# Will this change to a Trainium2 kernel pass its check?

The kernel runs 3 model parts in a row (vith, stable3, phimoe) on the 8 cores of one Trainium2 chip. It is written with Tile and Bass and kept as a source tree under src/, which a build step joins into one file. The check builds it, runs it in the instruction-level simulator with the race detector on, and compares the outputs with a reference. The source before the change passes.

## The change

~~~diff
--- a/src/common/consts.py
+++ b/src/common/consts.py
@@ -11,9 +11,6 @@
         nc.vector.memset(self.filler[:], 0.0)
         self.ones = pool.tile([P, P], BF16, name="ones")
         nc.gpsimd.memset(self.ones[:], 1.0)
-        self.row0 = pool.tile([P, P], BF16, name="row0")
-        nc.gpsimd.memset(self.row0[:], 0.0)
-        nc.gpsimd.memset(self.row0[0:1, :], 1.0)
         self.power = pool.tile([P, 1], F32, name="power")
         nc.gpsimd.memset(self.power[:], -0.5)
         self.mask_q = self._mask(cx, "mask_q", -1, 1)
--- a/src/common/exchange.py
+++ b/src/common/exchange.py
@@ -1,4 +1,4 @@
-from src.common.base import EVERYONE
+from src.common.base import EVERYONE, ROWS
 class Round:
     def __init__(self, cx, bufs, name):
         self.bufs = bufs
@@ -6,13 +6,17 @@
         self.block = cx.tc.collective(replica_groups=EVERYONE, shared_outs=outs, sems=len(outs), stream=name)
         self.cc = self.block.__enter__()
         self.sems = dict(zip(bufs, self.cc.sems))
-    def push(self, name, in_, out=None, **form):
-        inc = self.cc.remote_dma_broadcast_einops(self.bufs[name] if out is None else out, in_, remote_sem=self.sems[name], **form)
+    def _push(self, name, moves, form, pattern, sizes):
+        inc = 0
+        for out, in_ in moves:
+            inc += self.cc.remote_dma_broadcast_einops(out, in_, remote_sem=self.sems[name], sizes=sizes, **{form: pattern})
         self.cc.wait_inc(self.sems[name], inc, acquire=[self.bufs[name]])
-    def gather(self, name, in_, pattern, out=None, **sizes):
-        self.push(name, in_, out, repeat=pattern, sizes=sizes)
-    def deal(self, name, part, blocks, width):
-        self.push(name, part, rearrange="R (S j) (u c) -> S (u j) R c", sizes=dict(u=blocks, c=width))
+    def gather(self, name, moves, pattern, **sizes):
+        self._push(name, moves, "repeat", pattern, sizes)
+    def deal(self, name, part, rows, width):
+        buf = self.bufs[name]
+        moves = [(buf[b * rows : (b + 1) * rows], part[:, :, b * width : (b + 1) * width]) for b in range(buf.shape[0] // rows)]
+        self._push(name, moves, "rearrange", "R (S j) t c -> S (t j) R c", dict(c=width, t=rows // ROWS))
     def close(self):
         self.block.__exit__(None, None, None)
 
--- a/src/common/rows.py
+++ b/src/common/rows.py
@@ -1,28 +1,24 @@
-from src.common.base import ALU, BF16, F32, P, ROWS, spans
+from src.common.base import ALU, BF16, F32, P, spans
 class Blocks:
-    def __init__(self, cx, blocks, name):
+    def __init__(self, cx, blocks, rows, name):
         nc = cx.nc
-        self.n, tiles = blocks, P // (blocks * ROWS)
-        n = tiles * ROWS
-        e = cx.keep.tile([n, tiles, blocks, ROWS], BF16, name=f"{name}_e")
-        src = cx.c.ident[:n, :n].rearrange("p (t j) -> p t j", j=ROWS)
+        self.n, self.rows, self.all = blocks, rows, blocks * rows
+        e = cx.work.tile([rows, blocks, rows], BF16, name=f"{name}_e", tag="setup_e", bufs=1)
         for b in range(blocks):
-            nc.vector.tensor_copy(out=e[:, :, b, :], in_=src)
+            nc.vector.tensor_copy(out=e[:, b, :], in_=cx.c.ident[:rows, :rows])
         ps = cx.ps_m.tile([P, 512], F32, name="mm", tag="mm")
-        flat = e[:].rearrange("p t b j -> p (t b j)")
-        nc.tensor.matmul(ps[:, :P], flat, flat, start=True, stop=True)
-        self.avg = cx.keep.tile([P, P], F32, name=f"{name}_avg")
-        nc.vector.tensor_scalar(out=self.avg[:], in0=ps[:, :P], scalar1=1.0 / blocks, scalar2=None, op0=ALU.mult)
-        sel = cx.keep.tile([blocks, tiles, blocks, ROWS], BF16, name=f"{name}_sel")
-        one = cx.c.ident[:blocks, :blocks].unsqueeze(2).to_broadcast([blocks, blocks, ROWS])
-        for t in range(tiles):
-            nc.vector.tensor_copy(out=sel[:, t, :, :], in_=one)
-        self.sel = sel[:].rearrange("b t c j -> b (t c j)")
+        flat = e[:].rearrange("p b r -> p (b r)")
+        nc.tensor.matmul(ps[: self.all, : self.all], flat, flat, start=True, stop=True)
+        self.avg = cx.keep.tile([self.all, self.all], F32, name=f"{name}_avg")
+        nc.vector.tensor_scalar(out=self.avg[:], in0=ps[: self.all, : self.all], scalar1=1.0 / blocks, scalar2=None, op0=ALU.mult)
+        sel = cx.keep.tile([blocks, blocks, rows], BF16, name=f"{name}_sel")
+        nc.vector.tensor_copy(out=sel[:], in_=cx.c.ident[:blocks, :blocks].unsqueeze(2).to_broadcast([blocks, blocks, rows]))
+        self.sel = sel[:].rearrange("b c r -> b (c r)")
     def spread(self, cx, vec, out, width):
         for a, b in spans(width):
             ps = cx.ps_t.tile([P, 512], F32, name="tp", tag="tp")
-            cx.nc.tensor.matmul(ps[:, : b - a], self.sel, vec[:, a:b], start=True, stop=True)
-            cx.nc.scalar.copy(out=out[:, a:b], in_=ps[:, : b - a])
+            cx.nc.tensor.matmul(ps[: self.all, : b - a], self.sel, vec[:, a:b], start=True, stop=True)
+            cx.nc.scalar.copy(out=out[: self.all, a:b], in_=ps[: self.all, : b - a])
 def summed(cx, ps, got, rows, a, b, extra, moved=()):
     nc = cx.nc
     terms = [(m, x, c, d) for m, x, c, d in moved]
@@ -31,8 +27,8 @@
         terms.append((one[:rows, :rows], t, 0, b - a))
     for i, (m, x, c, d) in enumerate(terms):
         nc.tensor.matmul(ps[:rows, c:d], m, x, start=i == 0, stop=i == len(terms) - 1)
-def row_stats(cx, pieces, rows, blocks, eps, name):
-    nc, pool = cx.nc, cx.work
+def row_stats(cx, pieces, blocks, eps, name):
+    nc, pool, rows = cx.nc, cx.work, blocks.all
     st = pool.tile([P, 4, 6], F32, name=f"{name}_st", tag="ln_st")
     for i, x in enumerate(pieces):
         nc.vector.bn_stats(out=st[:rows, i, :], in_=x)
@@ -41,7 +37,7 @@
     nc.vector.scalar_tensor_tensor(out=mv[:rows, 1:2], in0=mv[:rows, 0:1], scalar=mv[:rows, 0:1], in1=mv[:rows, 1:2], op0=ALU.mult, op1=ALU.add)
     yield
     ps = cx.ps_t.tile([P, 512], F32, name="tp", tag="tp")
-    nc.tensor.matmul(ps[:rows, :2], blocks.avg[:rows, :rows], mv[:rows, :], start=True, stop=True)
+    nc.tensor.matmul(ps[:rows, :2], blocks.avg[:], mv[:rows, :], start=True, stop=True)
     all_ = pool.tile([P, 2], F32, name=f"{name}_all", tag="ln_all")
     nc.vector.tensor_scalar(out=all_[:rows, :], in0=ps[:rows, :2], scalar1=0.0, scalar2=None, op0=ALU.add)
     rs = pool.tile([P, 1], F32, name=f"{name}_rs", tag="ln_rs", bufs=3)
@@ -60,36 +56,30 @@
         at = c.stop
     nc.vector.scalar_tensor_tensor(out=h[:rows, :width], in0=t[:rows, :width], scalar=rs[:rows, 0:1], in1=bias[:rows, :width], op0=ALU.mult, op1=ALU.add)
     return h
-def turned(cx, h, rows, blocks, width, out):
-    nc = cx.nc
-    nb = width // P
-    tiles = rows // (blocks * ROWS)
+def turned(cx, h, blocks, width, out):
+    nc, nb, n = cx.nc, width // P, blocks.rows
     ps = cx.ps_t.tile([P, 8, P], BF16, name="tp", tag="tp")
     for i in range(nb):
-        nc.tensor.transpose(out=ps[:, i, :rows], in_=h[:rows, i * P : (i + 1) * P], identity=cx.c.ident[:rows, :rows])
-    for b in range(blocks):
-        src = ps[:, :nb, :rows].rearrange("p i (t b j) -> p b i t j", t=tiles, b=blocks)[:, b]
-        dst = out[:, b * nb : (b + 1) * nb, :].rearrange("p i (t j) -> p i t j", t=tiles)
-        (nc.vector.tensor_copy if b % 2 else nc.scalar.copy)(out=dst, in_=src)
+        nc.tensor.transpose(out=ps[:, i, : blocks.all], in_=h[: blocks.all, i * P : (i + 1) * P], identity=cx.c.ident[: blocks.all, : blocks.all])
+    for b in range(blocks.n):
+        (nc.vector.tensor_copy if b % 2 else nc.scalar.copy)(out=out[:, b * nb : (b + 1) * nb, :], in_=ps[:, :nb, b * n : (b + 1) * n])
 class Picks:
-    def __init__(self, cx, pairs, few, many, name):
-        nc = cx.nc
-        tiles = P // (many * ROWS)
-        n = tiles * ROWS
-        src = cx.c.ident[:n, :n].rearrange("p (t j) -> p t j", j=ROWS)
+    def __init__(self, cx, pairs, few, pitch, many, name):
+        nc, n = cx.nc, P // many
+        src = cx.c.ident[:n, :n]
         side = []
-        for blocks in (few, many):
-            e = cx.work.tile([n, blocks, tiles, blocks, ROWS], BF16, name=f"{name}_{blocks}", tag=f"{name}_{blocks}", bufs=1)
-            nc.gpsimd.memset(e[:], 0.0)
+        for blocks, step in ((few, pitch), (many, n)):
+            e = cx.work.tile([n, blocks, blocks, step], BF16, name=f"{name}_{blocks}", tag=f"setup_{blocks}", bufs=1)
+            nc.vector.memset(e[:], 0.0)
             for b in range(blocks):
-                nc.gpsimd.tensor_copy(out=e[:, b, :, b, :], in_=src)
+                nc.vector.tensor_copy(out=e[:, b, b, :n], in_=src)
             side.append(e)
-        self.rows = tiles * few * ROWS
+        self.rows = few * pitch
         self.m = cx.arena.tile(name)
         self.at = {p: i for i, p in enumerate(pairs)}
         for p, i in self.at.items():
             ps = cx.ps_t.tile([P, 512], F32, name="tp", tag="tp")
-            l, r = (side[x][:, p[x]].rearrange("p t b j -> p (t b j)") for x in range(2))
+            l, r = (side[x][:, p[x]].rearrange("p b r -> p (b r)") for x in range(2))
             nc.tensor.matmul(ps[: self.rows, :P], l, r, start=True, stop=True)
             nc.vector.tensor_copy(out=self.m[: self.rows, i, :], in_=ps[: self.rows, :P])
     def __getitem__(self, pair):
--- a/src/main.py
+++ b/src/main.py
@@ -1,6 +1,6 @@
 from src.common.base import ALL_AXES
 from src.schedule import Program
-ROWS_SPLIT = ("vith_w_o", "vith_w_down", "stable3_w_o")
+ROWS_SPLIT = ("vith_w_down", "stable3_w_o")
 COLS_SPLIT = ("vith_w_q", "vith_w_k", "vith_w_v", "vith_w_up", "stable3_w_q", "stable3_w_k", "stable3_w_v", "phimoe_gates")
 VECS_SPLIT = ("vith_b_q", "vith_b_k", "vith_b_v", "vith_b_up")
 EXPERTS_SPLIT = ("phimoe_w_gate", "phimoe_w_up", "phimoe_w_down")
--- a/src/memory.py
+++ b/src/memory.py
@@ -2,18 +2,19 @@
 LIMIT = 154 * 1024
 END = 16
 PLAN = {f"v_x{t}": ((P, 1280), BF16, 0, 0) for t in range(6)}
-PLAN |= {f"v_{n}": ((P, 640), BF16, 0, 4) for n in ("g_m", "b_m")}
+PLAN |= {f"v_{n}{g}": ((P, 640), BF16, 0, 4) for n in ("g_m", "b_m") for g in "AB"}
 PLAN |= {f"p_{n}{x}": ((P, 16, 448), BF16, 12 if x else 8, END) for n in ("gate", "up") for x in range(2)}
 PLAN |= {
     "v_raw": ((P, 3, 10, 160), BF16, 0, 0),
     "v_wqkv": ((P, 3, 10, 160), BF16, 0, 0),
     "v_bias": ((P, 3, 160), BF16, 0, 0),
     "s_bias": ((P, 3, 320), BF16, 2, 11),
+    "s_b32": ((P, 20, 32), BF16, 2, 3),
     "mixT0": ((P, 3, P), BF16, 0, 13),
     "mixT1": ((P, 3, P), BF16, 0, 13),
     "v_qkT": ((P, 4, 768), BF16, 0, 1),
     "v_v": ((P, 6, 2, 81), BF16, 0, 1),
-    "v_wo": ((P, 2, 1280), BF16, 0, 1),
+    "v_wo": ((P, 10, 1280), BF16, 0, 4),
     "v_up": ((P, 10, 640), BF16, 0, 7),
     "v_down": ((P, 5, 1280), BF16, 0, 7),
     "s_w": ((P, 3, 10, 320), BF16, 1, 11),
@@ -21,7 +22,8 @@
     "s_wo": ((P, 3, 2560), BF16, 5, 13),
     "s_qkT": ((P, 8, 512), BF16, 7, 13),
     "s_v": ((P, 4, 4, 81), BF16, 7, 13),
-    "s_pick": ((64, 8, P), BF16, 0, 15),
+    "s_pickA": ((64, 8, P), BF16, 0, 13),
+    "s_pickB": ((P, 8, P), BF16, 0, 15),
     "p_g_m": ((P, 512), BF16, 8, 13),
     "p_b_m": ((P, 512), BF16, 8, 13),
     "p_gspread": ((P, 3, 2, P), BF16, 8, 15),
@@ -36,13 +38,13 @@
 for g, n, own, rows, mlp, end, deal, over in (("A", 2, 64, 2, 4, 4, 4, 6), ("B", 4, 128, 4, 5, 7, 7, 9)):
     PLAN |= {
         f"v_own{g}": ((own, 640), BF16, 0, rows),
-        f"v_part{g}": ((P, n, 1280), BF16, 1, rows),
-        f"v_goto{g}": ((own, 8, 640), BF16, 0, rows),
+        f"v_mix{g}": ((P, n, 2, 80), BF16, 1, rows),
+        f"v_goto{g}": ((own // 2, 8, 160), BF16, 0, rows),
         f"v_x1{g}": ((own, 640), F32, rows, over),
         f"v_h{g}": ((P, 10, n * 16), BF16, rows, mlp),
         f"v_hT{g}": ((P, 8, 10, n * 16), BF16, 0, end),
         f"v_hid{g}": ((P, 5, n, P), BF16, mlp, end),
-        f"v_part2{g}": ((P, n, 1280), BF16, mlp, end + 1),
+        f"v_part{g}": ((P, n, 1280), BF16, mlp, end + 1),
         f"v_gotm{g}": ((own, 8, 640), BF16, 0 if g == "A" else 5, over),
         f"v_y{g}": ((own, 640), BF16, over, END),
     }
--- a/src/phimoe/rows.py
+++ b/src/phimoe/rows.py
@@ -2,7 +2,7 @@
 from src.common.base import F32, P
 from src.phimoe import config as C
 def norm(cx, y1, acc, t, avg):
-    for stats in rows.row_stats(cx, [acc], P, avg, C.EPS, "p_m"):
+    for stats in rows.row_stats(cx, [acc], avg, C.EPS, "p_m"):
         if not stats:
             yield
     yield rows.scaled(cx, [y1[:]], *stats, P, t["g_m"], t["b_m"], C.BLOCK, "p_m")
--- a/src/schedule.py
+++ b/src/schedule.py
@@ -19,7 +19,7 @@
         self.A = cx.arena = Arena(cx, PLAN, LIMIT)
         self.stream = Stream(cx)
         self.x1, self.y0 = {}, {}
-        self.y1, self.part, self.buf, self.round = {}, {}, {}, None
+        self.y1, self.buf, self.round = {}, {}, None
     def start(self):
         cx, A = self.cx, self.A
         xs = [A.tile(f"v_x{t}") for t in range(V.TILES)]
@@ -29,8 +29,10 @@
         cx.pid_rows = bass.ds(cx.nc.sync.partition_id() * ROWS, ROWS)
         self.own = {g: v_weights.own_rows(cx, g) for g in V.GROUPS}
         self.vh = Heads(cx, "v", V.HEADS, V.TILES, V.SCALE, False)
-        self.avg2, self.avg4 = Blocks(cx, 2, "avg2"), Blocks(cx, 4, "avg4")
-        self.picks = Picks(cx, list(dict.fromkeys((p[0], p[1]) for p in S.PIECES + S.TAILS)), 2, 4, "s_pick")
+        self.blocks = {g: Blocks(cx, V.BLOCKS, n, f"v_{g}") for g, n in V.ROWS_OF.items()}
+        self.blocks4 = Blocks(cx, S.BLOCKS, P // S.BLOCKS, "s")
+        pairs = list(dict.fromkeys((p[0], p[1]) for p in S.PIECES + S.TAILS))
+        self.picks = {g: Picks(cx, pairs, V.BLOCKS, n, S.BLOCKS, f"s_pick{g}") for g, n in V.ROWS_OF.items()}
         self.turn = Turned(cx)
         self.open("v_gotoA", "v_gotoB", "v_hTA", "v_hTB", "v_gotmA")
         warm(cx, 24)
@@ -42,32 +44,33 @@
         for n in names:
             self.buf[n] = self.cx.dram(f"{n}_all", [CORES, *OUT[n]], BF16) if n in OUT else self.A.tile(n)
         self.round = Round(self.cx, {n: self.buf[n][tuple(slice(None) for _ in self.buf[n].shape)] for n in names}, names[0])
-    def deal_vith(self, name, g):
-        self.round.deal(f"v_got{name}{g}", self.part[g][:].rearrange("p t c -> p (t c)"), 2 * len(V.GROUPS[g]), V.BLOCK)
     def vith_attention(self):
         cx = self.cx
-        self.part = {g: self.A.tile(f"v_part{g}") for g in V.GROUPS}
-        return v_attention.steps(cx, self.vh, self.turn, self.vt["wo"], self.part, lambda g: self.deal_vith("o", g))
+        mix = {g: self.A.tile(f"v_mix{g}") for g in V.GROUPS}
+        def deal(g):
+            self.round.deal(f"v_goto{g}", mix[g][:].rearrange("p t h e -> p t (h e)"), V.ROWS_OF[g], V.COLS)
+        return v_attention.steps(cx, self.vh, mix, deal)
     def vith_rows(self, g):
         cx = self.cx
-        for out in v_rows.attention_out(cx, g, self.buf[f"v_goto{g}"], self.own[g], self.vt, self.avg2):
+        for out in v_rows.attention_out(cx, g, self.buf[f"v_goto{g}"], self.own[g], self.vt, self.blocks[g]):
             yield
         self.x1[g], h = out
         mine = self.A.tile(f"v_h{g}")
-        turned(cx, h, V.ROWS_OF[g], V.BLOCKS, V.BLOCK, mine)
-        self.round.gather(f"v_hT{g}", mine[:], "R p k n -> S p R k n")
+        turned(cx, h, self.blocks[g], V.BLOCK, mine)
+        self.round.gather(f"v_hT{g}", [(self.buf[f"v_hT{g}"][:], mine[:])], "R p k n -> S p R k n")
         yield
     def vith_mlp(self, g):
-        self.part[g] = self.A.tile(f"v_part2{g}")
-        yield from v_mlp.steps(self.cx, g, self.buf[f"v_hT{g}"], self.vt, self.part[g])
-        self.deal_vith("m", g)
+        part = self.A.tile(f"v_part{g}")
+        yield from v_mlp.steps(self.cx, g, self.buf[f"v_hT{g}"], self.vt, part)
+        self.round.deal(f"v_gotm{g}", part[:], V.ROWS_OF[g], V.BLOCK)
     def hand_over(self, g):
         cx = self.cx
-        self.y0[g], pieces = v_rows.layer_out(cx, g, self.buf[f"v_gotm{g}"], self.x1[g], self.vt, self.avg2)
-        for x in s_rows.norm(cx, self.y0[g], pieces, 64, self.avg2):
+        self.y0[g], pieces = v_rows.layer_out(cx, g, self.buf[f"v_gotm{g}"], self.x1[g], self.vt, self.blocks[g])
+        for x in s_rows.norm(cx, self.y0[g], pieces, self.blocks[g]):
             yield
-        out = self.buf[f"s_x{g}"][:].rearrange("p t (b c) -> p (t b) c", b=2)
-        self.round.gather(f"s_x{g}", x[:64, :], "R (u j) c -> S (R j) u c", out, j=ROWS)
+        buf, n = self.buf[f"s_x{g}"], V.ROWS_OF[g]
+        moves = [(buf[:, :, b * V.BLOCK : (b + 1) * V.BLOCK], x[b * n : b * n + 32, :]) for b in range(V.BLOCKS)]
+        self.round.gather(f"s_x{g}", moves, "R (t j) c -> S (R j) t c", t=2)
         yield
     def stable3_qkv(self, g):
         return s_qkv.steps(self.cx, self.sh, g, self.buf[f"s_x{g}"], self.st, self.st["bias"])
@@ -75,41 +78,42 @@
         cx, A = self.cx, self.A
         part, tail = A.tile(f"s_part{g}"), A.tile(f"s_tail{g}")
         yield from s_attention.steps(cx, self.sh, self.turn, g, self.st["wo"], part, tail)
-        self.round.deal(f"s_got{g}", part[:].rearrange("p t c -> p (t c)"), 8, S.NB)
-        self.round.deal(f"s_gott{g}", tail[:].rearrange("p t c -> p (t c)"), 8, S.LB)
+        self.round.deal(f"s_got{g}", part[:], 32, S.NB)
+        self.round.deal(f"s_gott{g}", tail[:], 32, S.LB)
     def stable3_out(self, g):
-        self.y1[g] = s_rows.layer_out(self.cx, g, self.buf[f"s_got{g}"], self.buf[f"s_gott{g}"], self.y0[g], self.picks)
+        self.y1[g] = s_rows.layer_out(self.cx, g, self.buf[f"s_got{g}"], self.buf[f"s_gott{g}"], self.y0[g], self.picks[g])
         yield
     def experts_norm(self):
         cx = self.cx
         yield from self.stable3_out("A")
         y, _, acc = self.y1["A"]
-        for h in p_rows.norm(cx, y, acc, self.pt, self.avg4):
+        for h in p_rows.norm(cx, y, acc, self.pt, self.blocks4):
             yield
         mine = self.A.tile("p_h")
-        turned(cx, h, P, M.BLOCKS, M.BLOCK, mine)
-        self.round.gather("p_hT", mine[:], "R p k n -> S p R k n")
+        turned(cx, h, self.blocks4, M.BLOCK, mine)
+        self.round.gather("p_hT", [(self.buf["p_hT"][:], mine[:])], "R p k n -> S p R k n")
         yield
     def experts(self):
         cx, A = self.cx, self.A
         hid, part = A.tile("p_hid"), A.tile("p_part")
         yield from experts.hidden(cx, self.buf["p_hT"], self.pt, self.gates, hid)
         yield from experts.down(cx, hid, self.pt, part)
-        self.round.deal("p_got", part[:].rearrange("p t c -> p (t c)"), 8, M.BLOCK)
+        self.round.deal("p_got", part[:], 32, M.BLOCK)
         self.y2 = p_rows.layer_out(cx, self.buf["p_got"], self.y1["A"][0])
-    def send(self, rows, n, out, tiles, blocks, width, first, name):
-        cx = self.cx
-        all_ = self.buf[name]
-        self.round.gather(name, rows[:n, :], "R n c -> S R n c")
+    def send(self, rows, n, out, tiles, width, first, name):
+        cx, all_ = self.cx, self.buf[name]
+        self.round.gather(name, [(all_[:, :, :], rows[:])], "R n c -> S R n c")
         o = cx.outs[out].rearrange("(t r j) c -> t r j c", r=CORES, j=ROWS)
-        for i, t in enumerate(tiles):
-            for b in range(blocks):
-                at = (i * blocks + b) * ROWS
+        for b in range(all_.shape[1] // n):
+            for i, t in enumerate(tiles):
+                at = b * n + i * ROWS
                 cx.nc.sync.dma_start(out=o[t, :, :, first + b * width : first + (b + 1) * width], in_=all_[:, at : at + ROWS, :])
+    def send_vith(self, g):
+        self.send(self.y0[g], V.ROWS_OF[g], 0, V.GROUPS[g], V.BLOCK, 0, f"y0{g}")
     def send_stable3(self, g):
         y, z, _ = self.y1[g]
-        self.send(y, P, 1, S.GROUPS[g], 4, S.NB, 0, f"y1{g}")
-        self.send(z, P, 1, S.GROUPS[g], 4, S.LB, S.NEXT, f"z1{g}")
+        self.send(y, 32, 1, S.GROUPS[g], S.NB, 0, f"y1{g}")
+        self.send(z, 32, 1, S.GROUPS[g], S.LB, S.NEXT, f"z1{g}")
     def second_layer(self):
         self.sh = Heads(self.cx, "s", S.HEADS, S.TILES, S.SCALE, True)
     def third_layer(self):
@@ -117,7 +121,7 @@
         self.pt, loads = p_weights.loads(cx)
         self.stream.load(loads + p_weights.expert_loads(cx, self.pt, 0))
     def spread_third(self):
-        p_weights.spread_vectors(self.cx, self.pt, self.avg4)
+        p_weights.spread_vectors(self.cx, self.pt, self.blocks4)
         self.gates = p_weights.spread_gates(self.cx, self.pt["gates"])
     def run(self):
         cx = self.cx
@@ -129,7 +133,7 @@
         self.start()
         self.st, loads = s_weights.loads(cx)
         load(loads)
-        v_weights.spread_vectors(cx, self.vt, self.avg2)
+        v_weights.spread_vectors(cx, self.vt, self.blocks)
         weave(self.vith_attention())
         bias = s_weights.bias_row(cx, self.st)
         weave(bias, {-1: [self.vith_rows("A")]})
@@ -147,9 +151,9 @@
         run(qkv)
         weave(self.stable3_attention("B"), {2: [self.experts_norm()]})
         load(p_weights.down_loads(cx, self.pt))
-        weave(self.experts(), {1: [lambda: self.send(self.y0["A"], 64, 0, V.GROUPS["A"], 2, V.BLOCK, 0, "y0A")],
-            2: [self.stable3_out("B")], 3: [lambda: self.send(self.y0["B"], 128, 0, V.GROUPS["B"], 2, V.BLOCK, 0, "y0B")],
+        weave(self.experts(), {1: [lambda: self.send_vith("A")],
+            2: [self.stable3_out("B")], 3: [lambda: self.send_vith("B")],
             4: [lambda: self.send_stable3("A")], 6: [lambda: self.send_stable3("B")]})
-        self.send(self.y2, P, 2, (0, 1), 4, M.BLOCK, 0, "y2")
+        self.send(self.y2, 32, 2, (0, 1), M.BLOCK, 0, "y2")
         self.round.close()
 
--- a/src/stable3/qkv.py
+++ b/src/stable3/qkv.py
@@ -30,7 +30,7 @@
                 at += b - a
                 for k in range(C.NK):
                     nc.tensor.matmul(out, xT[i][:, k, :], w[:, j, k, a:b], start=k == 0, stop=False)
-                nc.tensor.matmul(out, cx.c.row0[:], bias[:, j, a:b], start=False, stop=True)
+                nc.tensor.matmul(out, cx.c.ones[:], bias[:, j, a:b], start=False, stop=True)
         cos, sin = t["cos"][:, tiles[i], :], t["sin"][:, tiles[i], :]
         turned(cx, nat[i], ps[:, 0, :480].rearrange("p (h e) -> p h e", e=80), 0, 6, cos, sin)
         turned(cx, nat[i], ps[:, 1, :160].rearrange("p (h e) -> p h e", e=80), 6, 2, cos, sin)
--- a/src/stable3/rows.py
+++ b/src/stable3/rows.py
@@ -1,13 +1,14 @@
 from src.common import rows
 from src.common.base import ALU, BF16, F32, P
 from src.stable3 import config as C
-def norm(cx, y0, pieces, n, avg):
-    for stats in rows.row_stats(cx, [p[:n] for p in pieces], n, avg, C.EPS, "s_a"):
+def norm(cx, y0, pieces, blocks):
+    for stats in rows.row_stats(cx, pieces, blocks, C.EPS, "s_a"):
         if not stats:
             yield
     mean, rs = stats
+    n = blocks.all
     x = cx.work.tile([P, 640], BF16, name="s_x", bufs=1)
-    cx.nc.vector.tensor_scalar(out=x[:n, :], in0=y0[:n, :], scalar1=mean[:n, 0:1], scalar2=rs[:n, 0:1], op0=ALU.subtract, op1=ALU.mult)
+    cx.nc.vector.tensor_scalar(out=x[:n, :], in0=y0[:], scalar1=mean[:n, 0:1], scalar2=rs[:n, 0:1], op0=ALU.subtract, op1=ALU.mult)
     yield x
 def layer_out(cx, group, got, tail, y0, picks):
     nc = cx.nc
--- a/src/stable3/weights.py
+++ b/src/stable3/weights.py
@@ -19,14 +19,17 @@
     return [(wo, wo[:n, k, :], cx.ins["stable3_w_o"][k * P : k * P + n, :]) for k, n in enumerate(C.WIDTHS)]
 def bias_row(cx, t):
     nc = cx.nc
-    t["bias"] = cx.arena.tile("s_bias")
-    nc.gpsimd.memset(t["bias"][:], 0.0)
+    bias = t["bias"] = cx.arena.tile("s_bias")
+    terms = [(x, h, k) for h, x in enumerate(("w", "low")) for k in range(C.NK)]
+    vec = cx.arena.tile("s_b32")
+    nc.gpsimd.memset(vec[:], 0.0)
+    nc.gpsimd.tensor_copy(out=vec[:, :, 0:1], in_=t["b_a"][:].rearrange("p h (k o) -> p (h k) o", o=1))
     for i in range(3):
         ps = cx.ps_m.tile([P, 512], F32, name="mm", tag="mm")
-        for k in range(C.NK):
-            for h, x in enumerate(("w", "low")):
-                nc.tensor.matmul(ps[0:1, : C.COLS], t["b_a"][:, h, k : k + 1], t[x][:, i, k, :], start=k == 0 and h == 0, stop=k == C.NK - 1 and h == 1)
-        nc.scalar.copy(out=t["bias"][0:1, i, :], in_=ps[0:1, : C.COLS])
+        for n, (x, h, k) in enumerate(terms):
+            g = n % 4
+            nc.tensor.matmul(ps[32 * g : 32 * g + 32, : C.COLS], vec[:, h * C.NK + k, :], t[x][:, i, k, :], start=n < 4, stop=n >= len(terms) - 4)
+        nc.scalar.copy(out=bias[:, i, :], in_=ps[:, : C.COLS])
         yield i
 def fold(cx, t):
     nc, w, low, g = cx.nc, t["w"], t["low"], t["g_a"]
--- a/src/vith/attention.py
+++ b/src/vith/attention.py
@@ -1,23 +1,15 @@
 from src.common.attention import Unit
 from src.common.base import BF16, P
-from src.common.matmul import wide_rows
 from src.common.order import pipeline
 from src.vith import config as C
-def steps(cx, hs, turn, wo, parts, finished):
+def steps(cx, hs, mixes, finished):
     units, ends = [], {}
     for g, tiles in C.GROUPS.items():
         for i in range(0, len(tiles), 2):
-            mix = cx.work.tile([P, 2, C.HEADS, 80], BF16, name="v_mix", tag="mix", bufs=3)
-            units += [Unit(hs, tiles[i : i + 2], [h], mix) for h in range(C.HEADS)]
-            ends[len(units) - 1] = g, i, i + 2 == len(tiles)
-    def share(u):
-        if u not in ends:
-            return
-        g, i, last = ends[u]
-        lhs = [turn(units[u].mix, j, (128, 32)) for j in range(2)]
-        for j in range(2):
-            wide_rows(cx, lhs[j], lambda k, a, b: wo[:, k, a:b], C.WIDTH, lambda a, b: parts[g][:, i + j, a:b], j)
-        if last:
-            finished(g)
-    return pipeline(len(units), (0, lambda u: units[u].scores()), (1, lambda u: units[u].lift()), (2, lambda u: units[u].blend()), (3, share), (1, lambda u: units[u].weights()))
+            units += [Unit(hs, tiles[i : i + 2], [h], mixes[g][:, i : i + 2]) for h in range(C.HEADS)]
+        ends[len(units) - 1] = g
+    def end(u):
+        if u in ends:
+            finished(ends[u])
+    return pipeline(len(units), (0, lambda u: units[u].scores()), (1, lambda u: units[u].lift()), (2, lambda u: units[u].blend()), (2, end), (1, lambda u: units[u].weights()))
 
--- a/src/vith/config.py
+++ b/src/vith/config.py
@@ -9,5 +9,5 @@
 EPS = 1e-6
 SCALE = 0.111803399
 GROUPS = {"A": (2, 3), "B": (4, 5, 0, 1)}
-ROWS_OF = {"A": 64, "B": 128}
+ROWS_OF = {"A": 32, "B": 64}
 
--- a/src/vith/qkv.py
+++ b/src/vith/qkv.py
@@ -17,7 +17,7 @@
         out = ps[:, : 3 * C.COLS].rearrange("p (i n) -> p i n", i=3)
         for k in range(C.NK):
             nc.tensor.matmul(out, hT[t][:, k, :], w[:, :, k, :], start=k == 0, stop=False)
-        nc.tensor.matmul(out, cx.c.row0[:], bias[:], start=False, stop=True)
+        nc.tensor.matmul(out, cx.c.ones[:], bias[:], start=False, stop=True)
         nat[t] = cx.work.tile([P, 2 * C.HEADS, 80], BF16, name="v_nat")
         nc.scalar.copy(out=nat[t][:].rearrange("p h e -> p (h e)"), in_=ps[:, : 2 * C.COLS])
         nc.scalar.copy(out=hs.v[:, t, :, :80], in_=ps[:, 2 * C.COLS : 3 * C.COLS].rearrange("p (h e) -> p h e", h=C.HEADS))
--- a/src/vith/rows.py
+++ b/src/vith/rows.py
@@ -1,30 +1,44 @@
 from src.common import rows
-from src.common.base import F32, P, spans
+from src.common.base import BF16, F32, P, spans
 from src.vith import config as C
 HALF = 320
 def attention_out(cx, group, got, own, t, blocks):
     nc, n = cx.nc, C.ROWS_OF[group]
+    tp = cx.ps_t.tile([P, 16, 64], BF16, name="tp", tag="tp")
+    flat = got[:].rearrange("r s c -> r (s c)")
+    for k in range(C.NK):
+        nc.tensor.transpose(out=tp[:, k, :n], in_=flat[:, k * P : (k + 1) * P], identity=cx.c.ident[:n, :n])
+    mT = cx.work.tile([P, C.NK, 64], BF16, name="v_mT", bufs=1)
+    nc.vector.tensor_copy(out=mT[:, :5, :n], in_=tp[:, :5, :n])
+    nc.scalar.copy(out=mT[:, 5:, :n], in_=tp[:, 5 : C.NK, :n])
     x1 = cx.arena.tile(f"v_x1{group}")
     ps = cx.ps_s.tile([P, 2, 512], F32, name="sc", tag="sc")
     pieces = []
     for i, (a, b) in enumerate(spans(C.BLOCK, HALF)):
-        bias = [(blocks.sel[:, :n], t["b_o"][:, a:b], 0, b - a)]
-        rows.summed(cx, ps[:, i, :], got, n, a, b, [own], bias)
-        pieces.append(ps[:n, i, : b - a])
-        nc.scalar.copy(out=x1[:n, a:b], in_=pieces[-1])
-    for stats in rows.row_stats(cx, pieces, n, blocks, C.EPS, "v_m"):
+        out = ps[: blocks.all, i, : b - a]
+        terms = [(cx.c.ident[: blocks.all], [own[:, a:b]] * C.BLOCKS), (blocks.sel, [t["b_o"][:, a:b]] * C.BLOCKS)]
+        terms += [(mT[:, k, :n], [t["wo"][:, k, x * C.BLOCK + a : x * C.BLOCK + b] for x in range(C.BLOCKS)]) for k in range(C.NK)]
+        for k, (lhs, rhs) in enumerate(terms):
+            for x in range(C.BLOCKS):
+                part = slice(x * n, (x + 1) * n)
+                nc.tensor.matmul(out[part], lhs[:, part] if k < 2 else lhs, rhs[x], start=k == 0, stop=k == len(terms) - 1)
+        pieces.append(out)
+        nc.scalar.copy(out=x1[:, a:b], in_=out)
+        if i == 0:
+            yield
+    for stats in rows.row_stats(cx, pieces, blocks, C.EPS, "v_m"):
         if not stats:
             yield
-    yield x1, rows.scaled(cx, [x1[:n, :]], *stats, n, t["g_m"], t["b_m"], C.BLOCK, "v_m")
+    yield x1, rows.scaled(cx, [x1[:]], *stats, blocks.all, t["g_m", group], t["b_m", group], C.BLOCK, "v_m")
 def layer_out(cx, group, got, x1, t, blocks):
-    nc, n = cx.nc, C.ROWS_OF[group]
+    nc, n = cx.nc, blocks.all
     y = cx.arena.tile(f"v_y{group}")
     ps = cx.ps_s.tile([P, 2, 512], F32, name="sc", tag="sc")
     pieces = []
     for i, (a, b) in enumerate(spans(C.BLOCK, HALF)):
-        bias = [(blocks.sel[:, :n], t["b_down"][:, a:b], 0, b - a)]
+        bias = [(blocks.sel, t["b_down"][:, a:b], 0, b - a)]
         rows.summed(cx, ps[:, i, :], got, n, a, b, [x1], bias)
         pieces.append(ps[:n, i, : b - a])
-        nc.scalar.copy(out=y[:n, a:b], in_=pieces[-1])
+        nc.scalar.copy(out=y[:, a:b], in_=pieces[-1])
     return y, pieces
 
--- a/src/vith/weights.py
+++ b/src/vith/weights.py
@@ -33,12 +33,8 @@
     ins, t = cx.ins, {}
     for n in ("wo", "up", "down"):
         t[n] = cx.arena.tile(f"v_{n}")
-    nc = cx.nc
-    nc.gpsimd.memset(t["wo"][32:64, 1, :], 0.0)
-    nc.gpsimd.memset(t["wo"][64:, 1, :], 0.0)
     t["b_up"] = cx.keep.tile([P, C.NM], BF16, name="v_b_up")
-    w_o = ins["vith_w_o"]
-    loads = [(t["wo"], t["wo"][:, 0, :], w_o[0:P, :]), (t["wo"], t["wo"][: C.COLS - P, 1, :], w_o[P:, :])]
+    loads = [(t["wo"], t["wo"][:], ins["vith_w_o"].rearrange("(k p) n -> p k n", p=P))]
     for n in ("b_o", "g_m", "b_m", "b_down"):
         t[n] = cx.keep.tile([C.BLOCKS, C.BLOCK], BF16, name=f"v_{n}_row")
         loads.append((t[n], t[n][:], ins[f"vith_{n}"].rearrange("(b c) -> b c", b=C.BLOCKS)))
@@ -48,15 +44,16 @@
     return t, loads
 def spread_vectors(cx, t, blocks):
     for n in ("g_m", "b_m"):
-        row, t[n] = t[n], cx.arena.tile(f"v_{n}")
-        blocks.spread(cx, row, t[n], C.BLOCK)
+        for g in C.GROUPS:
+            t[n, g] = cx.arena.tile(f"v_{n}{g}")
+            blocks[g].spread(cx, t[n], t[n, g], C.BLOCK)
 def own_rows(cx, group):
-    tiles = C.GROUPS[group]
+    tiles, n = C.GROUPS[group], C.ROWS_OF[group]
     x = cx.arena.tile(f"v_own{group}")
     src = cx.ins["vith_x"].rearrange("(t p) (b c) -> t b p c", p=P, b=C.BLOCKS)
-    for i, t in enumerate(tiles):
-        for b in range(C.BLOCKS):
-            at = (i * C.BLOCKS + b) * ROWS
+    for b in range(C.BLOCKS):
+        for i, t in enumerate(tiles):
+            at = b * n + i * ROWS
             cx.nc.sync.dma_start(out=x[at : at + ROWS, :], in_=src[t, b, cx.pid_rows, :])
     return x
 
~~~

## Review

The diff renames and moves entries of PLAN in src/memory.py: v_wo grows to (P, 10, 1280), v_g_m and v_b_m split into A and B, and s_b32, v_mix and s_pickA are new. Which phases and shapes does the file give every tile before the change?

~~~text
$ cat -n src/memory.py | sed -n '1,80p'
1	from src.common.base import BF16, F32, P
2	LIMIT = 154 * 1024
3	END = 16
4	PLAN = {f"v_x{t}": ((P, 1280), BF16, 0, 0) for t in range(6)}
5	PLAN |= {f"v_{n}": ((P, 640), BF16, 0, 4) for n in ("g_m", "b_m")}
6	PLAN |= {f"p_{n}{x}": ((P, 16, 448), BF16, 12 if x else 8, END) for n in ("gate", "up") for x in range(2)}
7	PLAN |= {
8	    "v_raw": ((P, 3, 10, 160), BF16, 0, 0),
9	    "v_wqkv": ((P, 3, 10, 160), BF16, 0, 0),
10	    "v_bias": ((P, 3, 160), BF16, 0, 0),
11	    "s_bias": ((P, 3, 320), BF16, 2, 11),
12	    "mixT0": ((P, 3, P), BF16, 0, 13),
13	    "mixT1": ((P, 3, P), BF16, 0, 13),
14	    "v_qkT": ((P, 4, 768), BF16, 0, 1),
15	    "v_v": ((P, 6, 2, 81), BF16, 0, 1),
16	    "v_wo": ((P, 2, 1280), BF16, 0, 1),
17	    "v_up": ((P, 10, 640), BF16, 0, 7),
18	    "v_down": ((P, 5, 1280), BF16, 0, 7),
19	    "s_w": ((P, 3, 10, 320), BF16, 1, 11),
20	    "s_low": ((P, 3, 10, 320), BF16, 1, 4),
21	    "s_wo": ((P, 3, 2560), BF16, 5, 13),
22	    "s_qkT": ((P, 8, 512), BF16, 7, 13),
23	    "s_v": ((P, 4, 4, 81), BF16, 7, 13),
24	    "s_pick": ((64, 8, P), BF16, 0, 15),
25	    "p_g_m": ((P, 512), BF16, 8, 13),
26	    "p_b_m": ((P, 512), BF16, 8, 13),
27	    "p_gspread": ((P, 3, 2, P), BF16, 8, 15),
28	    "p_down": ((P, 7, 2048), BF16, 14, END),
29	    "p_h": ((P, 16, 32), BF16, 13, 14),
30	    "p_hT": ((P, 8, 16, 32), BF16, 10, 15),
31	    "p_hid": ((P, 7, 2, P), BF16, 14, END),
32	    "p_part": ((P, 2, 2048), BF16, 14, END),
33	    "p_got": ((P, 8, 512), BF16, 10, END),
34	    "p_y": ((P, 512), BF16, END, END),
35	}
36	for g, n, own, rows, mlp, end, deal, over in (("A", 2, 64, 2, 4, 4, 4, 6), ("B", 4, 128, 4, 5, 7, 7, 9)):
37	    PLAN |= {
38	        f"v_own{g}": ((own, 640), BF16, 0, rows),
39	        f"v_part{g}": ((P, n, 1280), BF16, 1, rows),
40	        f"v_goto{g}": ((own, 8, 640), BF16, 0, rows),
41	        f"v_x1{g}": ((own, 640), F32, rows, over),
42	        f"v_h{g}": ((P, 10, n * 16), BF16, rows, mlp),
43	        f"v_hT{g}": ((P, 8, 10, n * 16), BF16, 0, end),
44	        f"v_hid{g}": ((P, 5, n, P), BF16, mlp, end),
45	        f"v_part2{g}": ((P, n, 1280), BF16, mlp, end + 1),
46	        f"v_gotm{g}": ((own, 8, 640), BF16, 0 if g == "A" else 5, over),
47	        f"v_y{g}": ((own, 640), BF16, over, END),
48	    }
49	for g, over, qkv, att, deal, out in (("A", 6, 8, 10, 11, 13), ("B", 9, 11, 12, 14, 15)):
50	    PLAN |= {
51	        f"s_x{g}": ((P, 2, 1280), BF16, 5, qkv),
52	        f"s_part{g}": ((P, 2, 2048), BF16, att, deal + 1),
53	        f"s_tail{g}": ((P, 2, 512), BF16, att, deal + 1),
54	        f"s_got{g}": ((P, 8, 512), BF16, 10, out),
55	        f"s_gott{g}": ((P, 8, 128), BF16, 10, out),
56	        f"s_y{g}": ((P, 512), BF16, out, END),
57	        f"s_z{g}": ((P, 128), BF16, out, END),
58	    }
~~~

Every tile carries a shape and a first and last step, without fixed offsets; the placing code is not in these lines. The diff's schedule hunk builds Arena(cx, PLAN, LIMIT). Where is Arena placed, seen from the definitions and classes of src/common?

~~~text
$ grep -rnE '^class |^    def |^def |Arena|^ROWS|^P =|^CORES' src/common
src/common/norm.py:2:def measured(cx, x, rows, width, eps, name):
src/common/norm.py:14:def normalised(cx, x, mv, rs, rows, width, name):
src/common/norm.py:18:def transposed(cx, xh, rows, nk, put):
src/common/base.py:7:P = 128
src/common/base.py:8:CORES = 8
src/common/base.py:9:ROWS = P // CORES
src/common/base.py:13:def spans(width, step=512):
src/common/arena.py:4:def bytes_of(shape, dtype):
src/common/arena.py:9:def _first_fit(plan, order):
src/common/arena.py:22:def place(plan, limit, tries=400):
src/common/arena.py:35:class Arena:
src/common/arena.py:36:    def __init__(self, cx, plan, limit):
src/common/arena.py:40:    def tile(self, name):
src/common/stream.py:2:class Stream:
src/common/stream.py:3:    def __init__(self, cx):
src/common/stream.py:5:    def load(self, items):
src/common/order.py:1:def pipeline(n, *stages):
src/common/order.py:7:def weave(main, fillers=()):
src/common/order.py:9:    def fill(step):
src/common/order.py:21:def run(*gens):
src/common/order.py:25:def chain(*gens):
src/common/order.py:28:def some(gen, n):
src/common/rows.py:2:class Blocks:
src/common/rows.py:3:    def __init__(self, cx, blocks, name):
src/common/rows.py:21:    def spread(self, cx, vec, out, width):
src/common/rows.py:26:def summed(cx, ps, got, rows, a, b, extra, moved=()):
src/common/rows.py:34:def row_stats(cx, pieces, rows, blocks, eps, name):
src/common/rows.py:52:def scaled(cx, pieces, mean, rs, rows, gain, bias, width, name):
src/common/rows.py:63:def turned(cx, h, rows, blocks, width, out):
src/common/rows.py:74:class Picks:
src/common/rows.py:75:    def __init__(self, cx, pairs, few, many, name):
src/common/rows.py:95:    def __getitem__(self, pair):
src/common/consts.py:2:class Consts:
src/common/consts.py:3:    def __init__(self, cx):
src/common/consts.py:21:    def _mask(self, cx, name, step, rows):
src/common/attention.py:5:class Heads:
src/common/attention.py:6:    def __init__(self, cx, name, heads, tiles, scale, causal):
src/common/attention.py:15:    def put_qk(self, nat, t, copy):
src/common/attention.py:21:class Unit:
src/common/attention.py:22:    def __init__(self, hs, pair, heads, mix):
(63 lines in all)
~~~

Arena and place are in src/common/arena.py from line 22 on, ROWS is 16 from src/common/base.py line 9. How does place choose offsets from the steps, and what does Arena.tile do about a predecessor in the same bytes?

~~~text
$ cat -n src/common/arena.py | sed -n '1,60p'
1	import random
2	from src.common.base import BF16, F32
3	GRAIN = 32
4	def bytes_of(shape, dtype):
5	    n = 4 if dtype == F32 else 2
6	    for d in shape[1:]:
7	        n *= d
8	    return -(-n // GRAIN) * GRAIN
9	def _first_fit(plan, order):
10	    at = {}
11	    for name in order:
12	        shape, dtype, first, last = plan[name]
13	        size = bytes_of(shape, dtype)
14	        taken = sorted((at[m], at[m] + bytes_of(*plan[m][:2])) for m in at if plan[m][2] <= last and first <= plan[m][3])
15	        pos = 0
16	        for a, b in taken:
17	            if pos + size <= a:
18	                break
19	            pos = max(pos, b)
20	        at[name] = pos
21	    return at, max(at[n] + bytes_of(*plan[n][:2]) for n in at)
22	def place(plan, limit, tries=400):
23	    rng = random.Random(1)
24	    size = {n: bytes_of(*plan[n][:2]) for n in plan}
25	    best = None
26	    for i in range(tries):
27	        noise = {n: size[n] * (1 + (i > 0) * rng.uniform(-0.6, 0.6)) for n in plan}
28	        at, top = _first_fit(plan, sorted(plan, key=lambda n: (-noise[n], plan[n][2], n)))
29	        if best is None or top < best[1]:
30	            best = at, top
31	        if best[1] <= limit:
32	            return best[0]
33	    need = max((sum(size[n] for n in plan if plan[n][2] <= ph <= plan[n][3]), ph) for ph in range(20))
34	    raise AssertionError(f"arena: {best[1]} bytes, limit {limit}; {need[0]} are live in phase {need[1]}")
35	class Arena:
36	    def __init__(self, cx, plan, limit):
37	        self.plan, self.at = plan, place(plan, limit)
38	        self.top = max(self.at[n] + bytes_of(*plan[n][:2]) for n in plan)
39	        self.pool = cx.pool("arena", 1)
40	    def tile(self, name):
41	        shape, dtype, _, _ = self.plan[name]
42	        return self.pool.tile(list(shape), dtype, name=name, offset=self.at[name])
~~~

The listing named the functions in src/common/rows.py (rows 3 to 95) that the diff rewrites. How do spread, summed, row_stats and scaled use the row count, and which lines of gain and bias does scaled read?

~~~text
$ cat -n src/common/rows.py | sed -n '21,97p'
21	    def spread(self, cx, vec, out, width):
22	        for a, b in spans(width):
23	            ps = cx.ps_t.tile([P, 512], F32, name="tp", tag="tp")
24	            cx.nc.tensor.matmul(ps[:, : b - a], self.sel, vec[:, a:b], start=True, stop=True)
25	            cx.nc.scalar.copy(out=out[:, a:b], in_=ps[:, : b - a])
26	def summed(cx, ps, got, rows, a, b, extra, moved=()):
27	    nc = cx.nc
28	    terms = [(m, x, c, d) for m, x, c, d in moved]
29	    for t in [t[:rows, a:b] for t in extra] + [got[:rows, r, a:b] for r in range(8)]:
30	        one = cx.c.ident_f if t.dtype == F32 else cx.c.ident
31	        terms.append((one[:rows, :rows], t, 0, b - a))
32	    for i, (m, x, c, d) in enumerate(terms):
33	        nc.tensor.matmul(ps[:rows, c:d], m, x, start=i == 0, stop=i == len(terms) - 1)
34	def row_stats(cx, pieces, rows, blocks, eps, name):
35	    nc, pool = cx.nc, cx.work
36	    st = pool.tile([P, 4, 6], F32, name=f"{name}_st", tag="ln_st")
37	    for i, x in enumerate(pieces):
38	        nc.vector.bn_stats(out=st[:rows, i, :], in_=x)
39	    mv = pool.tile([P, 2], F32, name=f"{name}_mv", tag="ln_mv", bufs=3)
40	    nc.vector.bn_aggr(out=mv[:rows, :], in_=st[:rows, : len(pieces), :])
41	    nc.vector.scalar_tensor_tensor(out=mv[:rows, 1:2], in0=mv[:rows, 0:1], scalar=mv[:rows, 0:1], in1=mv[:rows, 1:2], op0=ALU.mult, op1=ALU.add)
42	    yield
43	    ps = cx.ps_t.tile([P, 512], F32, name="tp", tag="tp")
44	    nc.tensor.matmul(ps[:rows, :2], blocks.avg[:rows, :rows], mv[:rows, :], start=True, stop=True)
45	    all_ = pool.tile([P, 2], F32, name=f"{name}_all", tag="ln_all")
46	    nc.vector.tensor_scalar(out=all_[:rows, :], in0=ps[:rows, :2], scalar1=0.0, scalar2=None, op0=ALU.add)
47	    rs = pool.tile([P, 1], F32, name=f"{name}_rs", tag="ln_rs", bufs=3)
48	    nc.vector.scalar_tensor_tensor(out=rs[:rows, :], in0=all_[:rows, 0:1], scalar=all_[:rows, 0:1], in1=all_[:rows, 1:2], op0=ALU.mult, op1=ALU.subtract, reverse1=True)
49	    nc.vector.tensor_scalar(out=rs[:rows, :], in0=rs[:rows, :], scalar1=eps, scalar2=None, op0=ALU.add)
50	    nc.gpsimd.tensor_tensor(out=rs[:rows, :], in0=rs[:rows, :], in1=cx.c.power[:rows, :], op=ALU.pow)
51	    yield all_, rs
52	def scaled(cx, pieces, mean, rs, rows, gain, bias, width, name):
53	    nc = cx.nc
54	    h = cx.work.tile([P, 640], BF16, name=f"{name}_h", tag="rows_h", bufs=1)
55	    t = cx.work.tile([P, 640], F32, name=f"{name}_t", tag="rows_t", bufs=1)
56	    at = 0
57	    for x in pieces:
58	        c = slice(at, at + x.shape[-1])
59	        nc.vector.scalar_tensor_tensor(out=t[:rows, c], in0=x, scalar=mean[:rows, 0:1], in1=gain[:rows, c], op0=ALU.subtract, op1=ALU.mult)
60	        at = c.stop
61	    nc.vector.scalar_tensor_tensor(out=h[:rows, :width], in0=t[:rows, :width], scalar=rs[:rows, 0:1], in1=bias[:rows, :width], op0=ALU.mult, op1=ALU.add)
62	    return h
63	def turned(cx, h, rows, blocks, width, out):
64	    nc = cx.nc
65	    nb = width // P
66	    tiles = rows // (blocks * ROWS)
67	    ps = cx.ps_t.tile([P, 8, P], BF16, name="tp", tag="tp")
68	    for i in range(nb):
69	        nc.tensor.transpose(out=ps[:, i, :rows], in_=h[:rows, i * P : (i + 1) * P], identity=cx.c.ident[:rows, :rows])
70	    for b in range(blocks):
71	        src = ps[:, :nb, :rows].rearrange("p i (t b j) -> p b i t j", t=tiles, b=blocks)[:, b]
72	        dst = out[:, b * nb : (b + 1) * nb, :].rearrange("p i (t j) -> p i t j", t=tiles)
73	        (nc.vector.tensor_copy if b % 2 else nc.scalar.copy)(out=dst, in_=src)
74	class Picks:
75	    def __init__(self, cx, pairs, few, many, name):
76	        nc = cx.nc
77	        tiles = P // (many * ROWS)
78	        n = tiles * ROWS
79	        src = cx.c.ident[:n, :n].rearrange("p (t j) -> p t j", j=ROWS)
80	        side = []
81	        for blocks in (few, many):
82	            e = cx.work.tile([n, blocks, tiles, blocks, ROWS], BF16, name=f"{name}_{blocks}", tag=f"{name}_{blocks}", bufs=1)
83	            nc.gpsimd.memset(e[:], 0.0)
84	            for b in range(blocks):
85	                nc.gpsimd.tensor_copy(out=e[:, b, :, b, :], in_=src)
86	            side.append(e)
87	        self.rows = tiles * few * ROWS
88	        self.m = cx.arena.tile(name)
89	        self.at = {p: i for i, p in enumerate(pairs)}
90	        for p, i in self.at.items():
91	            ps = cx.ps_t.tile([P, 512], F32, name="tp", tag="tp")
92	            l, r = (side[x][:, p[x]].rearrange("p t b j -> p (t b j)") for x in range(2))
93	            nc.tensor.matmul(ps[: self.rows, :P], l, r, start=True, stop=True)
94	            nc.vector.tensor_copy(out=self.m[: self.rows, i, :], in_=ps[: self.rows, :P])
95	    def __getitem__(self, pair):
96	        return self.m[: self.rows, self.at[pair], :]
~~~

Arena lines 9 to 21 let two tiles share bytes exactly when their step ranges are disjoint, and tile passes the chosen offset to the pool; scaled (rows.py 52 to 62) reads gain and bias over [:rows]. So each PLAN range is meant to cover the real use. In which order does src/schedule.py, named by the diff, take and use v_wo and v_goto?

~~~text
$ cat -n src/schedule.py | sed -n '1,72p'
1	import concourse.bass as bass
2	from src.common.arena import Arena
3	from src.common.attention import Heads, Turned
4	from src.common.base import BF16, CORES, P, ROWS
5	from src.common.context import Context
6	from src.common.exchange import Round
7	from src.common.matmul import warm
8	from src.common.order import chain, run, some, weave
9	from src.common.rows import Blocks, Picks, turned
10	from src.common.stream import Stream
11	from src.memory import LIMIT, PLAN
12	from src.phimoe import config as M, experts, rows as p_rows, weights as p_weights
13	from src.stable3 import attention as s_attention, config as S, qkv as s_qkv, rows as s_rows, weights as s_weights
14	from src.vith import attention as v_attention, config as V, mlp as v_mlp, qkv as v_qkv, rows as v_rows, weights as v_weights
15	OUT = {"y0A": (64, V.BLOCK), "y0B": (P, V.BLOCK), "y1A": (P, S.NB), "z1A": (P, S.LB), "y1B": (P, S.NB), "z1B": (P, S.LB), "y2": (P, M.BLOCK)}
16	class Program:
17	    def __init__(self, tc, ins, outs):
18	        cx = self.cx = Context(tc, ins, outs)
19	        self.A = cx.arena = Arena(cx, PLAN, LIMIT)
20	        self.stream = Stream(cx)
21	        self.x1, self.y0 = {}, {}
22	        self.y1, self.part, self.buf, self.round = {}, {}, {}, None
23	    def start(self):
24	        cx, A = self.cx, self.A
25	        xs = [A.tile(f"v_x{t}") for t in range(V.TILES)]
26	        first, loads = v_weights.first_loads(cx, xs)
27	        self.vt, rest = v_weights.rest_loads(cx)
28	        self.stream.load(loads + rest)
29	        cx.pid_rows = bass.ds(cx.nc.sync.partition_id() * ROWS, ROWS)
30	        self.own = {g: v_weights.own_rows(cx, g) for g in V.GROUPS}
31	        self.vh = Heads(cx, "v", V.HEADS, V.TILES, V.SCALE, False)
32	        self.avg2, self.avg4 = Blocks(cx, 2, "avg2"), Blocks(cx, 4, "avg4")
33	        self.picks = Picks(cx, list(dict.fromkeys((p[0], p[1]) for p in S.PIECES + S.TAILS)), 2, 4, "s_pick")
34	        self.turn = Turned(cx)
35	        self.open("v_gotoA", "v_gotoB", "v_hTA", "v_hTB", "v_gotmA")
36	        warm(cx, 24)
37	        w, bias = v_weights.fold_qkv(cx, first)
38	        run(v_qkv.steps(cx, self.vh, w, bias, xs))
39	    def open(self, *names):
40	        if self.round:
41	            self.round.close()
42	        for n in names:
43	            self.buf[n] = self.cx.dram(f"{n}_all", [CORES, *OUT[n]], BF16) if n in OUT else self.A.tile(n)
44	        self.round = Round(self.cx, {n: self.buf[n][tuple(slice(None) for _ in self.buf[n].shape)] for n in names}, names[0])
45	    def deal_vith(self, name, g):
46	        self.round.deal(f"v_got{name}{g}", self.part[g][:].rearrange("p t c -> p (t c)"), 2 * len(V.GROUPS[g]), V.BLOCK)
47	    def vith_attention(self):
48	        cx = self.cx
49	        self.part = {g: self.A.tile(f"v_part{g}") for g in V.GROUPS}
50	        return v_attention.steps(cx, self.vh, self.turn, self.vt["wo"], self.part, lambda g: self.deal_vith("o", g))
51	    def vith_rows(self, g):
52	        cx = self.cx
53	        for out in v_rows.attention_out(cx, g, self.buf[f"v_goto{g}"], self.own[g], self.vt, self.avg2):
54	            yield
55	        self.x1[g], h = out
56	        mine = self.A.tile(f"v_h{g}")
57	        turned(cx, h, V.ROWS_OF[g], V.BLOCKS, V.BLOCK, mine)
58	        self.round.gather(f"v_hT{g}", mine[:], "R p k n -> S p R k n")
59	        yield
60	    def vith_mlp(self, g):
61	        self.part[g] = self.A.tile(f"v_part2{g}")
62	        yield from v_mlp.steps(self.cx, g, self.buf[f"v_hT{g}"], self.vt, self.part[g])
63	        self.deal_vith("m", g)
64	    def hand_over(self, g):
65	        cx = self.cx
66	        self.y0[g], pieces = v_rows.layer_out(cx, g, self.buf[f"v_gotm{g}"], self.x1[g], self.vt, self.avg2)
67	        for x in s_rows.norm(cx, self.y0[g], pieces, 64, self.avg2):
68	            yield
69	        out = self.buf[f"s_x{g}"][:].rearrange("p t (b c) -> p (t b) c", b=2)
70	        self.round.gather(f"s_x{g}", x[:64, :], "R (u j) c -> S (R j) u c", out, j=ROWS)
71	        yield
72	    def stable3_qkv(self, g):
~~~

Where in the woven program do vith_rows A and B, bias_row, fold and the mlp steps stand relative to one another?

~~~text
$ cat -n src/schedule.py | sed -n '94,156p'
94	        cx, A = self.cx, self.A
95	        hid, part = A.tile("p_hid"), A.tile("p_part")
96	        yield from experts.hidden(cx, self.buf["p_hT"], self.pt, self.gates, hid)
97	        yield from experts.down(cx, hid, self.pt, part)
98	        self.round.deal("p_got", part[:].rearrange("p t c -> p (t c)"), 8, M.BLOCK)
99	        self.y2 = p_rows.layer_out(cx, self.buf["p_got"], self.y1["A"][0])
100	    def send(self, rows, n, out, tiles, blocks, width, first, name):
101	        cx = self.cx
102	        all_ = self.buf[name]
103	        self.round.gather(name, rows[:n, :], "R n c -> S R n c")
104	        o = cx.outs[out].rearrange("(t r j) c -> t r j c", r=CORES, j=ROWS)
105	        for i, t in enumerate(tiles):
106	            for b in range(blocks):
107	                at = (i * blocks + b) * ROWS
108	                cx.nc.sync.dma_start(out=o[t, :, :, first + b * width : first + (b + 1) * width], in_=all_[:, at : at + ROWS, :])
109	    def send_stable3(self, g):
110	        y, z, _ = self.y1[g]
111	        self.send(y, P, 1, S.GROUPS[g], 4, S.NB, 0, f"y1{g}")
112	        self.send(z, P, 1, S.GROUPS[g], 4, S.LB, S.NEXT, f"z1{g}")
113	    def second_layer(self):
114	        self.sh = Heads(self.cx, "s", S.HEADS, S.TILES, S.SCALE, True)
115	    def third_layer(self):
116	        cx = self.cx
117	        self.pt, loads = p_weights.loads(cx)
118	        self.stream.load(loads + p_weights.expert_loads(cx, self.pt, 0))
119	    def spread_third(self):
120	        p_weights.spread_vectors(self.cx, self.pt, self.avg4)
121	        self.gates = p_weights.spread_gates(self.cx, self.pt["gates"])
122	    def run(self):
123	        cx = self.cx
124	        with cx.tc.manual_schedule():
125	            self.order()
126	        cx.close()
127	    def order(self):
128	        cx, load = self.cx, self.stream.load
129	        self.start()
130	        self.st, loads = s_weights.loads(cx)
131	        load(loads)
132	        v_weights.spread_vectors(cx, self.vt, self.avg2)
133	        weave(self.vith_attention())
134	        bias = s_weights.bias_row(cx, self.st)
135	        weave(bias, {-1: [self.vith_rows("A")]})
136	        fold = s_weights.fold(cx, self.st)
137	        weave(self.vith_mlp("A"), {0: [fold], 2: [self.vith_rows("B")]})
138	        self.open("s_xA", "v_gotmB", "s_xB")
139	        load(s_weights.out_loads(cx, self.st))
140	        weave(self.vith_mlp("B"), {2: [self.hand_over("A")], 6: [self.second_layer]})
141	        self.third_layer()
142	        weave(self.stable3_qkv("A"), {2: [self.hand_over("B")], 3: [self.spread_third]})
143	        self.open("s_gotA", "s_gottA", "p_hT", "s_gotB", "s_gottB", "p_got", *OUT)
144	        qkv = self.stable3_qkv("B")
145	        weave(self.stable3_attention("A"), {0: [some(qkv, 2)]})
146	        load(p_weights.expert_loads(cx, self.pt, 1))
147	        run(qkv)
148	        weave(self.stable3_attention("B"), {2: [self.experts_norm()]})
149	        load(p_weights.down_loads(cx, self.pt))
150	        weave(self.experts(), {1: [lambda: self.send(self.y0["A"], 64, 0, V.GROUPS["A"], 2, V.BLOCK, 0, "y0A")],
151	            2: [self.stable3_out("B")], 3: [lambda: self.send(self.y0["B"], 128, 0, V.GROUPS["B"], 2, V.BLOCK, 0, "y0B")],
152	            4: [lambda: self.send_stable3("A")], 6: [lambda: self.send_stable3("B")]})
153	        self.send(self.y2, P, 2, (0, 1), 4, M.BLOCK, 0, "y2")
154	        self.round.close()
~~~

The summed and scaled helpers were read; the diff also rewrites weights, attention and qkv of vith. What do the lines of src/vith, before the change, do in order: loads, unit steps, rows and mlp?

~~~text
$ grep -rnE 'tile\(|matmul\(|yield|load|def |wide_rows|ident' src/vith
src/vith/mlp.py:4:def steps(cx, group, hT, t, part):
src/vith/mlp.py:7:    hid = cx.arena.tile(f"v_hid{group}")
src/vith/mlp.py:9:        ps = cx.ps_m.tile([P, 512], F32, name="mm", tag="mm")
src/vith/mlp.py:12:            nc.tensor.matmul(out, t["up"][:, k, m * P : (m + 1) * P], hT[:, :, k, :], start=k == 0, stop=k == C.NK - 1)
src/vith/mlp.py:16:        yield m
src/vith/mlp.py:19:        yield C.NM + i
src/vith/rows.py:5:def attention_out(cx, group, got, own, t, blocks):
src/vith/rows.py:7:    x1 = cx.arena.tile(f"v_x1{group}")
src/vith/rows.py:8:    ps = cx.ps_s.tile([P, 2, 512], F32, name="sc", tag="sc")
src/vith/rows.py:17:            yield
src/vith/rows.py:18:    yield x1, rows.scaled(cx, [x1[:n, :]], *stats, n, t["g_m"], t["b_m"], C.BLOCK, "v_m")
src/vith/rows.py:19:def layer_out(cx, group, got, x1, t, blocks):
src/vith/rows.py:21:    y = cx.arena.tile(f"v_y{group}")
src/vith/rows.py:22:    ps = cx.ps_s.tile([P, 2, 512], F32, name="sc", tag="sc")
src/vith/attention.py:3:from src.common.matmul import wide_rows
src/vith/attention.py:6:def steps(cx, hs, turn, wo, parts, finished):
src/vith/attention.py:10:            mix = cx.work.tile([P, 2, C.HEADS, 80], BF16, name="v_mix", tag="mix", bufs=3)
src/vith/attention.py:13:    def share(u):
src/vith/attention.py:19:            wide_rows(cx, lhs[j], lambda k, a, b: wo[:, k, a:b], C.WIDTH, lambda a, b: parts[g][:, i + j, a:b], j)
src/vith/weights.py:3:def first_loads(cx, xs):
src/vith/weights.py:5:    t["g_a"] = cx.keep.tile([P, C.NK], BF16, name="v_g_a")
src/vith/weights.py:6:    t["b_a"] = cx.keep.tile([P, C.NK], BF16, name="v_b_a")
src/vith/weights.py:7:    t["row"] = cx.keep.tile([1, 3, C.COLS], BF16, name="v_bqkv")
src/vith/weights.py:8:    t["raw"] = cx.arena.tile("v_raw")
src/vith/weights.py:14:def fold_qkv(cx, t):
src/vith/weights.py:16:    ps = cx.ps_m.tile([P, 512], F32, name="mm", tag="mm")
src/vith/weights.py:18:    w = cx.arena.tile("v_wqkv")
src/vith/weights.py:19:    gain = cx.keep.tile([P, C.NK], F32, name="v_gain")
src/vith/weights.py:22:        nc.tensor.matmul(out, t["b_a"][:, k : k + 1], raw[:, :, k, :], start=k == 0, stop=False)
src/vith/weights.py:27:    nc.tensor.matmul(out, cx.c.ones[0:1, 0:1], t["row"][:], start=False, stop=True)
src/vith/weights.py:28:    bias = cx.arena.tile("v_bias")
src/vith/weights.py:32:def rest_loads(cx):
src/vith/weights.py:35:        t[n] = cx.arena.tile(f"v_{n}")
src/vith/weights.py:39:    t["b_up"] = cx.keep.tile([P, C.NM], BF16, name="v_b_up")
src/vith/weights.py:41:    loads = [(t["wo"], t["wo"][:, 0, :], w_o[0:P, :]), (t["wo"], t["wo"][: C.COLS - P, 1, :], w_o[P:, :])]
src/vith/weights.py:43:        t[n] = cx.keep.tile([C.BLOCKS, C.BLOCK], BF16, name=f"v_{n}_row")
src/vith/weights.py:44:        loads.append((t[n], t[n][:], ins[f"vith_{n}"].rearrange("(b c) -> b c", b=C.BLOCKS)))
src/vith/weights.py:45:    loads += [(t["b_up"], t["b_up"][:], ins["vith_b_up"].rearrange("(m p) -> p m", p=P))]
src/vith/weights.py:46:    loads += [(t["up"], t["up"][:], ins["vith_w_up"].rearrange("(k p) n -> p k n", p=P))]
src/vith/weights.py:47:    loads += [(t["down"], t["down"][:], ins["vith_w_down"].rearrange("(m p) n -> p m n", p=P))]
(55 lines in all)
~~~

Lines 135 to 137 of src/schedule.py gave the order: rows A is woven with bias_row, rows B with fold and mlp A, and the diff's phase ranges to 4 cover v_wo and gains if weave drains its fillers, which is open. Open too: the sc bank held over the new yield, y0 and pick rows in stable3, zero rows of v_bias, pool sizes. What do the lines naming these across src/ show?

~~~text
$ grep -rnE 'next\(|for g in|picks|y0\[|memset\(.*(bias|0\.0)|def pool|\.pool\(|tile_pool|ps_s\.tile|fill\(|\[0:1, :\]|[(]bias\[|step in' src
src/stable3/rows.py:10:    cx.nc.vector.tensor_scalar(out=x[:n, :], in0=y0[:n, :], scalar1=mean[:n, 0:1], scalar2=rs[:n, 0:1], op0=ALU.subtract, op1=ALU.mult)
src/stable3/rows.py:12:def layer_out(cx, group, got, tail, y0, picks):
src/stable3/rows.py:15:    ps = cx.ps_s.tile([P, 2, 512], F32, name="sc", tag="sc")
src/stable3/rows.py:17:        moved = [(picks[a, b], y0[: picks.rows, c0 : c0 + n], at, at + n) for a, b, at, n, c0 in pieces]
src/stable3/weights.py:18:    cx.nc.gpsimd.memset(wo[64:, 2, :], 0.0)
src/stable3/weights.py:23:    nc.gpsimd.memset(t["bias"][:], 0.0)
src/stable3/qkv.py:25:        ps = cx.ps_s.tile([P, 2, 512], F32, name="sc", tag="sc")
src/schedule.py:30:        self.own = {g: v_weights.own_rows(cx, g) for g in V.GROUPS}
src/schedule.py:33:        self.picks = Picks(cx, list(dict.fromkeys((p[0], p[1]) for p in S.PIECES + S.TAILS)), 2, 4, "s_pick")
src/schedule.py:49:        self.part = {g: self.A.tile(f"v_part{g}") for g in V.GROUPS}
src/schedule.py:66:        self.y0[g], pieces = v_rows.layer_out(cx, g, self.buf[f"v_gotm{g}"], self.x1[g], self.vt, self.avg2)
src/schedule.py:67:        for x in s_rows.norm(cx, self.y0[g], pieces, 64, self.avg2):
src/schedule.py:81:        self.y1[g] = s_rows.layer_out(self.cx, g, self.buf[f"s_got{g}"], self.buf[f"s_gott{g}"], self.y0[g], self.picks)
src/schedule.py:150:        weave(self.experts(), {1: [lambda: self.send(self.y0["A"], 64, 0, V.GROUPS["A"], 2, V.BLOCK, 0, "y0A")],
src/schedule.py:151:            2: [self.stable3_out("B")], 3: [lambda: self.send(self.y0["B"], 128, 0, V.GROUPS["B"], 2, V.BLOCK, 0, "y0B")],
src/common/arena.py:39:        self.pool = cx.pool("arena", 1)
src/common/order.py:2:    for step in range(n + max(lag for lag, _ in stages)):
src/common/order.py:9:    def fill(step):
src/common/order.py:15:        for g in [g for g in live if next(g, live) is live]:
src/common/order.py:17:    fill(-1)
src/common/order.py:19:        fill(step)
src/common/order.py:22:    for g in gens:
src/common/order.py:26:    for g in gens:
src/common/order.py:30:        if next(gen, gen) is gen:
src/common/rows.py:83:            nc.gpsimd.memset(e[:], 0.0)
src/common/consts.py:6:        nc.gpsimd.memset(self.ident[:], 0.0)
src/common/consts.py:11:        nc.vector.memset(self.filler[:], 0.0)
src/common/consts.py:15:        nc.gpsimd.memset(self.row0[:], 0.0)
src/common/consts.py:16:        nc.gpsimd.memset(self.row0[0:1, :], 1.0)
src/common/consts.py:23:        cx.nc.gpsimd.memset(t[:], 0.0)
src/common/attention.py:13:        nc.vector.memset(clear, 0.0)
src/common/attention.py:34:            ps = cx.ps_s.tile([P, 2 * BANK], F32, name="sc", tag="sc")
src/common/attention.py:99:            cx.nc.gpsimd.memset(t[:], 0.0)
src/common/matmul.py:12:        ps = cx.ps_s.tile([P, 2 * 512], F32, name="sc", tag="sc")
src/common/context.py:7:        self.keep = self.pool("keep", 1)
src/common/context.py:8:        self.work = self.pool("work", 2)
src/common/context.py:13:    def pool(self, name, bufs):
src/vith/rows.py:8:    ps = cx.ps_s.tile([P, 2, 512], F32, name="sc", tag="sc")
src/vith/rows.py:22:    ps = cx.ps_s.tile([P, 2, 512], F32, name="sc", tag="sc")
src/vith/weights.py:29:    nc.gpsimd.memset(bias[:], 0.0)
(45 lines in all)
~~~

The diff makes Round._push call remote_dma_broadcast_einops once per move on one semaphore and add the returned counts, and reuses tags setup_2 and setup_e at unequal shapes. Which docs lines define the broadcast, wait_inc, the tag's size rule and the output partition rule of matmul?

~~~text
$ grep -rnE 'def remote_dma_broadcast_einops|def wait_inc|same tag|tag.*(shape|size|largest|max)|start=True.*(partition|bank|clear)|(clear|zero).*start=|base partition|tile_position|start_partition.*(32|96)' docs
(library or docs, not printed)
~~~

The src grep showed v_bias zeroed by memset in weights line 29, y0[:picks.rows] in stable3 rows, and docs file 02-tile.md line 33 says one tag is sized by its largest tile, while psum pages describe clearing per bank and quadrant. Where does lib define the broadcast and wait_inc?

~~~text
$ grep -rnE 'def (remote_dma_broadcast|wait_inc|_wait_inc|_einops|remote_dma)|remote_dma_broadcast_einops|inc(s|rements)? .*(race|remote)|wait_inc.*(sum|total|all)' lib/concourse
(library or docs, not printed)
~~~

The diff also hands Unit a slice of v_mix in place of a whole work tile and deals the mix right after blend at lag 2. Which indices does Unit use on its mix, and which instruction writes it last?

~~~text
$ cat -n src/common/attention.py | sed -n '21,95p'
21	class Unit:
22	    def __init__(self, hs, pair, heads, mix):
23	        self.hs, self.pair, self.heads, self.mix = hs, pair, heads, mix
24	        self.nh = len(heads)
25	        self.h = slice(heads[0], heads[-1] + 1)
26	        self.keys = [(t + 1) if hs.causal else hs.tiles for t in pair]
27	    def scores(self):
28	        hs, cx = self.hs, self.hs.cx
29	        nc, nh = cx.nc, self.nh
30	        self.neg = cx.work.tile([P, 2, nh], BF16, name=f"{hs.name}_neg", tag=f"{hs.name}_neg", bufs=3)
31	        for i, t in enumerate(self.pair):
32	            keys = self.keys[i] * P
33	            pitch = keys if nh == 1 else max(P, 1 << (keys - 1).bit_length())
34	            ps = cx.ps_s.tile([P, 2 * BANK], F32, name="sc", tag="sc")
35	            view = ps[:, : nh * pitch].rearrange("p (h k) -> p h k", h=nh)
36	            for x, h in enumerate(self.heads):
37	                q = hs.qkT[:, h, t * P : (t + 1) * P]
38	                for a in range(0, keys, BANK):
39	                    b = min(keys, a + BANK)
40	                    nc.tensor.matmul(view[:, x, a:b], q, hs.qkT[:, hs.n + h, a:b], start=True, stop=not hs.causal)
41	                if hs.causal:
42	                    nc.tensor.matmul(view[:, x, keys - P : keys], cx.c.ident[:], cx.c.mask_q[:], start=False, stop=True)
43	            nc.vector.tensor_reduce(out=self.neg[:, i, :], in_=view[:, :, :keys], axis=AX.X, op=ALU.max, negate=True)
44	    def lift(self):
45	        hs, cx = self.hs, self.hs.cx
46	        nc, q0 = cx.nc, self.pair[0] * P
47	        for x0 in range(0, self.nh, 2):
48	            n = min(2, self.nh - x0)
49	            ps = cx.ps_t.tile([P, BANK], F32, name="tp", tag="tp")
50	            view = ps[LIFT : LIFT + 1, : n * 2 * P].rearrange("p (h q) -> p h q", h=n)
51	            for x in range(n):
52	                for i in range(2):
53	                    nc.tensor.matmul(view[:, x, i * P : (i + 1) * P], self.neg[:, i, x0 + x : x0 + x + 1], cx.c.ident[:], start=True, stop=True)
54	            h = self.heads[x0]
55	            nc.scalar.copy(out=hs.qkT[LIFT : LIFT + 1, h : h + n, q0 : q0 + 2 * P], in_=view)
56	    def _score_T(self, out, h, j, first, diag):
57	        hs, cx, q0 = self.hs, self.hs.cx, self.pair[0] * P
58	        cx.nc.tensor.matmul(out, hs.qkT[:, hs.n + h, j * P : (j + 1) * P], hs.qkT[:, h, q0 + first : q0 + 2 * P], start=True, stop=not diag)
59	        if diag:
60	            cx.nc.tensor.matmul(out[:, :P], cx.c.ident[:], cx.c.mask_k[:], start=False, stop=True)
61	    def weights(self):
62	        hs, cx = self.hs, self.hs.cx
63	        nc, full = cx.nc, self.pair[0] if hs.causal else hs.tiles
64	        self.prob = cx.work.tile([P, self.nh, self.keys[1], 2 * P], BF16, name=f"{hs.name}_prob", tag="prob")
65	        jobs = [[(x, j), (x, j + 1)] for x in range(self.nh) for j in range(0, full, 2)]
66	        if hs.causal:
67	            jobs += [[(x, full) for x in range(a, min(a + 2, self.nh))] for a in range(0, self.nh, 2)]
68	            jobs += [[(x, full + 1) for x in range(self.nh)]]
69	        for job in jobs:
70	            first = P if hs.causal and job[0][1] == self.pair[1] else 0
71	            diag = hs.causal and job[0][1] >= full
72	            w = 2 * P - first
73	            ps = cx.ps_m.tile([P, BANK], F32, name="mm", tag="mm")
74	            view = ps[:, : len(job) * w].rearrange("p (n q) -> p n q", q=w)
75	            for n, (x, j) in enumerate(job):
76	                self._score_T(view[:, n, :], self.heads[x], j, first, diag)
77	            (x0, j0), (x1, j1) = job[0], job[-1]
78	            dst = self.prob[:, x0, j0 : j1 + 1, first:] if x0 == x1 else self.prob[:, x0 : x1 + 1, j0, first:]
79	            nc.scalar.activation(dst, view, ACT.Exp, scale=hs.scale)
80	    def blend(self):
81	        hs, cx = self.hs, self.hs.cx
82	        nc, nh, E = cx.nc, self.nh, HEAD + 1
83	        for tiles in ([(0, 1)] if 2 * nh * E <= BANK else [(0,), (1,)]):
84	            n = len(tiles)
85	            ps = cx.ps_t.tile([P, BANK], F32, name="tp", tag="tp")
86	            out = ps[:, : n * nh * E].rearrange("p (i h e) -> p i h e", i=n, h=nh)
87	            for y, i in enumerate(tiles):
88	                for x, h in enumerate(self.heads):
89	                    for j in range(self.keys[i]):
90	                        nc.tensor.matmul(out[:, y, x, :], self.prob[:, x, j, i * P : (i + 1) * P], hs.v[:, j, h, :], start=j == 0, stop=j == self.keys[i] - 1)
91	            inv = cx.work.tile([P, n, nh, 1], F32, name=f"{hs.name}_inv", tag="att_inv")
92	            nc.vector.reciprocal(out=inv[:], in_=out[:, :, :, HEAD:])
93	            dst = self.mix[:, tiles[0] : tiles[-1] + 1, self.h, :]
94	            nc.vector.tensor_tensor(out=dst, in0=out[:, :, :, :HEAD], in1=inv[:].to_broadcast([P, n, nh, HEAD]), op=ALU.mult)
95	class Turned:
~~~

Unit writes mix last with the vector op of attention.py line 94, in blend, and a four-axis slice suits it. The lib grep pointed to tile.py line 952 for the broadcast and line 727 for wait_inc. Does Tile's wrapper forbid several broadcasts on one semaphore before one wait, and what does it return as the count?

~~~text
$ cat -n lib/concourse/tile.py | sed -n '952,1022p'
(library or docs, not printed)
~~~

Tile's wrapper (tile.py 952 to 1009) states no ban on several sends to one semaphore and returns each send's increment; the diff sums them before its one wait. Those lines do not show the descriptor limits. Still unread: the arena's real top, pool sizes in context.py and the end of weave. Does the check pass?

## Verdict

1. The change deals attention heads instead of partial sums, keeps the whole v_wo (steps 0 to 4), and orders rows block by block.
2. Memory: arena.py 9-21 separates tiles whose steps overlap. v_wo and the gains last to step 4, where schedule.py 137 runs rows B; s_b32 covers bias_row. By those sizes step 12 holds likely about 152,600 bytes of 157,696. Whether place finds a fit is open, as are the pool sizes.
3. PSUM: the x loop interleaves groups in one bank, and bias_row opens four. Per the docs, on TRN2 start=True clears the has_written bits, not the data, of the bank holding its output, in the 32-partition quadrants that the matmul writes; the parts start at 0 and 32 or 0 and 64, and at 32*g, so no group clears another.
4. row0 becomes ones: v_bias is zeroed (weights.py 29), and s_bias holds zeros or partial sums in all 128 rows, so ones adds them correctly.
5. Layout: deal, send, Blocks and Picks all use b * rows + tile * 16; group B's picks have pitch 64 and y0[:picks.rows] matches.
6. Semaphores: several moves raise one semaphore, and one wait takes their sum; tile.py 1009 returns each term. Descriptor limits were not read.
7. Order: attention.py 94 writes mix before the deal. Rows A now needs four fills to send; -1 and three steps give four. The sc bank held over the new yield likely meets only mm users; weave's end was not read.
8. The arena fit weighs most; it likely succeeds, so the kernel likely passes.

Forecast: passes.

## The check

~~~text
tile_stack_vith_stable3_phimoe.py: 29 modules, 1066 lines
Relative error of output 0 in the simulator: 3.379e-03
Relative error of output 1 in the simulator: 5.010e-03
Relative error of output 2 in the simulator: 6.046e-03
1 passed
~~~

## What the pass rests on

The changed kernel passed, with errors of at most 6.046e-03. The sum of increments in Round._push is a new rule: one wait covers all moves of a buffer, and the earlier tile.py lines returned only one send's term. What does wait_inc, at tile.py line 727, do with a count smaller than the sends issued?

~~~text
$ cat -n lib/concourse/tile.py | sed -n '727,806p'
(library or docs, not printed)
~~~

Which messages in the library name increments that no wait covers, or a race between increments of one semaphore?

~~~text
$ grep -rnE 'SemaphoreRace|unawaited|not waited|never waited|waited for' lib/concourse
(library or docs, not printed)
~~~

The docstring (tile.py 737 to 747) showed that readers of the acquired buffer wait until the semaphore gains inc, and the second look named SemaphoreRace as a subclass of RaceCondition, without its rule. What does the check report when the wait counts one move of several?

Round._push in src/common/exchange.py now issues several broadcasts for one buffer on one semaphore, and its single wait_inc takes the sum of their increments. The sum guards every read of v_gotm, s_x, s_got, s_gott and p_got. With only the last move's increment, increments of any of the moves can satisfy the wait, so a reader can start while the other moves are still arriving. The kernel should then fail in the race detector, likely with SemaphoreRace, since different increments can meet the one threshold.

~~~diff
--- a/src/common/exchange.py
+++ b/src/common/exchange.py
@@ -9,7 +9,7 @@
     def _push(self, name, moves, form, pattern, sizes):
         inc = 0
         for out, in_ in moves:
-            inc += self.cc.remote_dma_broadcast_einops(out, in_, remote_sem=self.sems[name], sizes=sizes, **{form: pattern})
+            inc = self.cc.remote_dma_broadcast_einops(out, in_, remote_sem=self.sems[name], sizes=sizes, **{form: pattern})
         self.cc.wait_inc(self.sems[name], inc, acquire=[self.bufs[name]])
     def gather(self, name, moves, pattern, **sizes):
         self._push(name, moves, "repeat", pattern, sizes)
~~~

Semaphore race: the build should succeed, and the run should stop with SemaphoreRace at the wait for a buffer filled by more than one move, likely v_gotmA, because increments of different moves can reach its count.

~~~text
tile_stack_vith_stable3_phimoe.py: 29 modules, 1066 lines
E   concourse.bass_interp.WorkerRaceCondition: Worker process crashed during simulation: 6 (exit code 1), 7 (exit code 1)
E   Worker 6 raised bass_rust.SemaphoreRace: SP (I-5371) waits for semaphore $113 collective_4_88 >= 16, which can be met by core 5 (I-1386) (incremented it to 2), core 5 (I-1387) (incremented it to 4), core 2 (I-1386) (incremented it to 6), core 6 (I-1386) (incremented it to 8), core 2 (I-1387) (incremented it to 10), core 6 (I-1387) (incremented it to 12), core 0 (I-1386) (incremented it to 14), core 0 (I-1387) (incremented it to 16) and also by core 4 (I-1386) (incremented it to 18), core 4 (I-1387) (incremented it to 20), core 1 (I-1386) (incremented it to 22), core 7 (I-1386) (incremented it to 24), core 1 (I-1387) (incremented it to 26), core 7 (I-1387) (incremented it to 28), core 3 (I-1386) (incremented it to 30), core 3 (I-1387) (incremented it to 32): on hardware the wait may pass after either.
E   (The other workers' errors are in this exception's `raised`, and on stderr.)
1 failed
~~~

## Why

In the changed src/common/exchange.py, Round._push sends each buffer in one or more moves on one semaphore, and its wait_inc takes the sum of their increments. That version passed. With inc = in place of inc +=, the run ended in SemaphoreRace: SP waited for collective_4_88 >= 16, the listed increments up to 16 were both of cores 5, 2, 6 and 0, and those of the other four cores brought it to 32. The message names no buffer, so v_gotmA stays unconfirmed. The runs isolate this sum alone; the arena's fit, the PSUM quadrants and the switch from row0 to ones were not tested apart. In these runs, the waits held where they counted every move sent for their buffer, and one failed where it counted only the last of several.

Read before the verdict: src/memory.py:1-80, src/common/arena.py:1-60, src/common/rows.py:21-97, src/schedule.py:1-72, src/schedule.py:94-156, src/common/attention.py:21-95, lib/concourse/tile.py:952-1022.
